# Will this change to a Trainium2 kernel pass its check?

The kernel runs 3 model parts in a row (tinystar, lstm, stablelm) on the 8 cores of one Trainium2 chip. It is written with Tile and Bass and kept as a source tree under src/, which a build step joins into one file. The check builds it, runs it in the instruction-level simulator with the race detector on, and compares the outputs with a reference. The source before the change passes.

## The change

~~~diff
--- a/src/common/order.py
+++ b/src/common/order.py
@@ -1,11 +1,11 @@
 from concourse import mybir
 from src.common.types import BANK_F32, F32, P
+SYNC = mybir.DependencyInfo(mybir.DependencyClass.Sync, mybir.DependencyReason.DATA)
 HAND = {mybir.EngineType.PE, mybir.EngineType.Activation, mybir.EngineType.DVE}
 def by_hand(tc, engines=HAND):
     return tc.manual_schedule(engines=engines)
 def after(tc, later, earlier, why):
-    sync = mybir.DependencyInfo(mybir.DependencyClass.Sync, mybir.DependencyReason.DATA)
-    tc.add_manual_dep(later.ins, earlier.ins.name, sync, reason=why)
+    tc.add_manual_dep(later.ins, earlier.ins.name, SYNC, reason=why)
 def keep_warm(env, bank, count):
     scratch = env.arena.bank(bank, [P, BANK_F32], F32, "warm")
     for _ in range(count):
--- a/src/common/stream.py
+++ b/src/common/stream.py
@@ -1,20 +1,27 @@
-RING = 8
+from src.common.order import SYNC
+RING, DEPTH = 2, 3
 class Stream:
     def __init__(self, env):
-        self.env, self.count = env, 0
+        self.env, self.count, self.gate = env, 0, None
         self.ring = [env.tc.alloc_semaphore(f"stream{i}") for i in range(RING)]
-    def issue(self, loads, limit=None):
-        for n, (tile, parts) in enumerate(loads, 1):
+    def hold(self, inst):
+        self.gate = inst
+    def issue(self, loads):
+        for tile, parts in loads:
+            pieces = [piece for part in parts for piece in cut(*part)]
             sem = self.ring[self.count % RING]
             self.count += 1
-            with self.env.tc.tile_critical(done={(sem, 16 * sum(cuts for _, _, cuts in parts)): [tile]}):
-                for part, source, cuts in parts:
-                    size = part.shape[1] // cuts
-                    for i in range(cuts):
-                        at = slice(i * size, (i + 1) * size)
-                        self.env.nc.sync.dma_start(out=part[:, at], in_=source[:, at]).then_inc(sem, 16)
-            if n == limit:
-                return
+            with self.env.tc.tile_critical(done={(sem, 16 * len(pieces)): [tile]}):
+                if self.gate is not None:
+                    self.env.tc.add_manual_dep(self.env.tc.active_crit_inst, self.gate.ins.name, SYNC, reason="stream hold")
+                    self.gate = None
+                for n, (out, source) in enumerate(pieces):
+                    if n >= DEPTH:
+                        self.env.nc.sync.wait_ge(sem, 16 * (n - DEPTH + 1))
+                    self.env.nc.sync.dma_start(out=out, in_=source).then_inc(sem, 16)
+def cut(part, source, cuts):
+    size = part.shape[1] // cuts
+    return [(part[:, i * size : (i + 1) * size], source[:, i * size : (i + 1) * size]) for i in range(cuts)]
 def blocks(source):
     return source.rearrange("(k p) n -> p k n", p=128)
 
--- a/src/lstm/layer.py
+++ b/src/lstm/layer.py
@@ -34,10 +34,12 @@
         return lambda k: self.trail[:, k, (i - 1) * c.SEQS : i * c.SEQS]
     def open_pair(self, m):
         self.gates = Gates(self.env, self.w, m)
-    def drive(self, m):
-        self.gates.drive(self.x, range(4))
-    def step(self, i):
-        state = advance(self.env, self.gates.recur(i, self.state(i)), self.cell)
+    def drive(self, **which):
+        return self.gates.drive(self.x, **which)
+    def recur(self, i):
+        return self.gates.recur(i, self.state(i))
+    def step(self, i, gates=None):
+        state = advance(self.env, gates or self.recur(i), self.cell)
         self.env.exchange.gather(self.trail[:, :, i * c.SEQS : (i + 1) * c.SEQS], state[:])
     def whole(self, j, banks):
         return WholeBlock(self.env, self.w, j, banks)
--- a/src/lstm/step.py
+++ b/src/lstm/step.py
@@ -8,14 +8,20 @@
         for i, acc in enumerate(self.acc):
             env.nc.tensor.matmul(acc[:], lhsT=w.gates[:], rhs=w.pick[:, 2 * i : 2 * i + 2, :], start=True, stop=True)
     def add(self, out, lhs, rhs):
-        self.env.nc.tensor.matmul(out, lhsT=lhs, rhs=rhs, start=False, stop=True, skip_group_check=True)
-    def drive(self, x, gates):
-        for g in gates:
+        return self.env.nc.tensor.matmul(out, lhsT=lhs, rhs=rhs, start=False, stop=True, skip_group_check=True)
+    def drive(self, x, steps=2, first=0):
+        if steps == 2:
+            runs = [(x[h][:, slot : slot + n], slice(at * c.CHUNK, (at + n) * c.CHUNK)) for h, slot, n, at in c.runs(3 * self.pair, 3)]
+        else:
+            runs = []
+            for at, n in ((0, 64), (64, 32)) if not first else ((96, 32), (128, 64)):
+                (h, slot, _, _), off = c.runs(3 * self.pair + at // c.CHUNK, 1)[0], at % c.CHUNK
+                runs.append((x[h][:, slot : slot + 1, :, off : off + n], slice(at, at + n)))
+        for g in range(4):
             for k in range(c.KB):
-                for half, slot, n, before in c.runs(3 * self.pair, 3):
-                    cols = slice(before * c.CHUNK, (before + n) * c.CHUNK)
-                    src = x[half][:, slot : slot + n, k % c.X_BLOCKS, :]
-                    self.add(self.acc[g // 2][:, g % 2, cols], self.w.w_in[:, k, g, :], src)
+                for src, cols in runs:
+                    last = self.add(self.acc[g // 2][:, g % 2, cols], self.w.w_in[:, k, g, :], src[:, :, k % c.X_BLOCKS, :])
+        return last
     def recur(self, i, state):
         cols = slice((i % 2) * c.SEQS, (i % 2 + 1) * c.SEQS)
         for g in range(4):
--- a/src/schedule.py
+++ b/src/schedule.py
@@ -33,18 +33,21 @@
 def tokens(env, tiny, lstm, stable, ins, homes):
     w, stream = tiny.w, env.stream
     tiny.begin(ins)
-    for loads in (w[0].attention_loads, w[0].up_loads, w[0].down_loads, w[1].attention_loads):
+    stream.issue(w[0].query_loads())
+    stream.hold(tiny.project(0))
+    for loads in (w[0].out_loads, w[0].up_loads, w[0].down_loads, w[1].query_loads, w[1].out_loads):
         stream.issue(loads())
-    tiny.attention(0)
+    tiny.attend(0)
     lstm.begin()
     stable.begin()
     stream.issue(w[1].up_loads())
     tiny.mlp_up(0)
     stream.issue(w[1].down_loads())
     tiny.mlp_down(0)
+    stream.hold(tiny.project(1))
     stream.issue(lstm.w.gate_loads())
     stream.issue(lstm.w.out_loads())
-    tiny.attention(1)
+    tiny.attend(1)
     env.exchange.open(lstm.shared() + stable.shared() + homes, 14)
     stream.issue(stable.w.qkv_loads())
     tiny.mlp_up(1)
@@ -52,19 +55,19 @@
 def steps(env, tiny, lstm, stable, y0, y1, outs):
     nc = env.nc
     keys = stable.keys.turn()
-    def fill(chain, budget):
-        while budget > 0:
-            cost = next(chain, None) if chain else None
+    def run(chain, spare):
+        for cost in chain:
+            if cost is None:
+                break
             if cost == "keys":
-                for _ in keys:
-                    pass
-                continue
-            if cost is None:
-                chain = None
-                cost = next(keys, None)
+                turn(1e9)
+        turn(spare)
+    def turn(spare):
+        while spare > 0:
+            cost = next(keys, None)
             if cost is None:
                 return
-            budget -= cost
+            spare -= cost
     def store_x(x):
         nc.scalar.dma_start(out=outs[1][0:P, :], in_=x[:, 0:1024])
     with by_hand(env.tc):
@@ -75,27 +78,27 @@
         store_tokens(env, y0, outs[0])
         stable.open()
         lstm.open_pair(0)
-        lstm.drive(0)
-        env.nc.scalar.preload_act_table_set("exp_and_others")
-        lstm.step(0)
-        fill(None, GAP + 1.5)
+        first = lstm.recur(0)
+        nc.scalar.preload_act_table_set("exp_and_others")
+        env.stream.hold(lstm.drive(steps=1, first=0))
+        stable.keys.begin()
+        lstm.step(0, first)
+        lstm.drive(steps=1, first=1)
+        turn(2.5)
         lstm.step(1)
         block = lstm.whole(0, (4, 5))
         block.residual(lstm.x)
         chain = stable.chain(block, store_x, lstm.trail, outs[2])
         lstm.open_pair(1)
-        lstm.drive(1)
-        fill(None, 1.5)
+        lstm.drive()
         for i in range(2, lstm_config.STEPS):
             lstm.step(i)
             if i % 2 and i + 1 < lstm_config.STEPS:
                 lstm.open_pair((i + 1) // 2)
-                lstm.drive((i + 1) // 2)
-                fill(chain, GAP - 1.0)
-            else:
-                fill(chain, GAP + 1.0)
-        for _ in range(40):
-            fill(chain, 1.0)
+                lstm.drive()
+            run(chain, 1.8)
+        for _ in range(6):
+            run(chain, 0.0)
     finish_rows(env, lstm, y1, outs[1])
 def finish_rows(env, lstm, y1, out):
     nc, arena = env.nc, env.arena
--- a/src/stablelm/attend.py
+++ b/src/stablelm/attend.py
@@ -5,16 +5,17 @@
 def scores(env, qz, kts):
     nc, arena = env.nc, env.arena
     sc = arena.tile("s.sc", [P, 2, 2, c.SEQS], F32)
+    columns = qz[:].rearrange("p h r b -> p (h r) b")
     for n, bank in enumerate(RAW_BANKS):
-        raw = arena.bank(bank, [P, PER_BANK, 2, 8], F32, "raw")
+        raw = arena.bank(bank, [P, 2, 8, PER_BANK], F32, "raw")
         for i in range(PER_BANK):
             b = n * PER_BANK + i
             for blk in range(2):
                 lhs = kts[b // c.PER][:, b % c.PER, blk, :]
-                nc.tensor.matmul(raw[:, i, blk, :], lhsT=lhs, rhs=qz[:, b].rearrange("p h r -> p (h r)"), start=True, stop=True)
+                nc.tensor.matmul(raw[:, blk, :, i], lhsT=lhs, rhs=columns[:, :, b], start=True, stop=True)
             if i % 16 == 15:
                 yield 1.0
-        picked = raw[:].rearrange("p b k (h r) -> p h k r b", h=c.HEADS)
+        picked = raw[:].rearrange("p k (h r) b -> p h k r b", h=c.HEADS)
         seqs = slice(n * PER_BANK, (n + 1) * PER_BANK)
         for h in range(c.HEADS):
             rows = slice(32 * h, 32 * h + 32)
@@ -54,7 +55,6 @@
     return p, pnew
 def turn_weights(env, p, pz):
     nc = env.nc
-    to = pz[:].rearrange("p b k h r -> p h k r b")
     for k in range(2):
         turned = env.arena.bank(5 - k, [P, 2, P], BF16, "pt")
         for r in range(2):
@@ -62,18 +62,19 @@
         for h in range(c.HEADS):
             rows = slice(32 * h, 32 * h + 32)
             if k:
-                nc.scalar.copy(to[rows, h, k], turned[rows])
+                nc.scalar.copy(pz[rows, k, h], turned[rows])
             else:
-                nc.vector.tensor_copy(to[rows, h, k], turned[rows])
+                nc.vector.tensor_copy(pz[rows, k, h], turned[rows])
 def products(env, vs, pz):
     nc, out = env.nc, []
+    columns = pz[:].rearrange("p k h r b -> p k (h r) b")
     for n in range(2):
-        acc = env.arena.bank(6 + n, [P, 64, c.HEADS, 2], F32, "pv")
+        acc = env.arena.bank(6 + n, [P, 8, 64], F32, "pv")
         for i in range(64):
             b = 64 * n + i
             for blk in range(2):
                 v = vs[b // c.PER][:, b % c.PER, blk * P : (blk + 1) * P]
-                nc.tensor.matmul(acc[:, i], lhsT=v, rhs=pz[:, b, blk].rearrange("p h r -> p (h r)"), start=blk == 0, stop=blk == 1)
+                nc.tensor.matmul(acc[:, :, i], lhsT=v, rhs=columns[:, blk, :, b], start=blk == 0, stop=blk == 1)
             if i % 16 == 15:
                 yield 1.0
         out.append(acc)
@@ -94,7 +95,7 @@
     mix = arena.tile("s.mix", [P, 2, c.SEQS], BF16)
     for n, acc in enumerate(accs):
         seqs = slice(64 * n, 64 * n + 64)
-        by_head = acc[:].rearrange("p b h r -> p h r b")
+        by_head = acc[:].rearrange("p (h r) b -> p h r b", h=c.HEADS)
         nc.scalar.copy(odd[:, :, seqs], by_head[64:128, :, 1])
         nc.vector.tensor_add(half[:, :, seqs], half[:, :, seqs], by_head[0:64, :, 0])
         for par in range(2):
--- a/src/stablelm/layer.py
+++ b/src/stablelm/layer.py
@@ -13,7 +13,7 @@
     def begin(self):
         self.w.biases()
     def open(self):
-        self.qz = self.env.arena.tile("s.qz", [P, c.SEQS, c.HEADS, 2], BF16)
+        self.qz = self.env.arena.tile("s.qz", [P, c.HEADS, 2, c.SEQS], BF16)
         self.env.nc.gpsimd.memset(self.qz[:], 0.0)
     def chain(self, block, store_x, trail, out):
         env, nc, w = self.env, self.env.nc, self.w
@@ -43,7 +43,7 @@
         self.keys.limit = c.PIECES
         yield "keys"
         sc = yield from attend.scores(env, self.qz, self.keys.kt)
-        pz = env.arena.tile("s.pz", [P, c.SEQS, 2, c.HEADS, 2], BF16)
+        pz = env.arena.tile("s.pz", [P, 2, c.HEADS, 2, c.SEQS], BF16)
         nc.gpsimd.memset(pz[:], 0.0)
         self.load_values(vs, values, c.PIECES)
         env.stream.issue(w.out_loads())
--- a/src/stablelm/load.py
+++ b/src/stablelm/load.py
@@ -42,10 +42,11 @@
         load = cache_piece(self.env, self.past, f"s.k{i % c.KEY_RING}", i)
         self.raw[i] = load[0]
         self.env.stream.issue([load])
+    def begin(self):
+        for i in range(c.KEY_RING):
+            self.load(i)
     def turn(self):
         env, nc = self.env, self.env.nc
-        for i in range(c.KEY_RING):
-            self.load(i)
         for i in range(c.PIECES):
             while i >= self.limit:
                 yield None
@@ -55,7 +56,7 @@
                 for b in range(4):
                     for blk in range(2):
                         nc.tensor.transpose(turned[:, b, blk, :], self.raw[i][:, 4 * n + b, blk * P : (blk + 1) * P], env.consts.ident[:])
-                if n % 2:
+                if (i * (c.PER // 4) + n) % 3 == 2:
                     nc.scalar.copy(kt[:, 4 * n : 4 * n + 4], turned[:])
                 else:
                     nc.vector.tensor_copy(kt[:, 4 * n : 4 * n + 4], turned[:])
--- a/src/stablelm/qkv.py
+++ b/src/stablelm/qkv.py
@@ -61,7 +61,6 @@
     return dup
 def turn_queries(env, dup, qz):
     nc = env.nc
-    to = qz[:].rearrange("p b h r -> p r h b")
     for i in range(2):
         turned = env.arena.bank(BANKS[i], [P, 2, P], BF16, "qt")
         for h in range(2):
@@ -70,7 +69,7 @@
         for r in range(2):
             rows = slice(64 * r, 64 * r + 64)
             if i:
-                nc.scalar.copy(to[rows, r, heads], turned[rows])
+                nc.scalar.copy(qz[rows, heads, r], turned[rows])
             else:
-                nc.vector.tensor_copy(to[rows, r, heads], turned[rows])
+                nc.vector.tensor_copy(qz[rows, heads, r], turned[rows])
 
--- a/src/tinystar/config.py
+++ b/src/tinystar/config.py
@@ -12,6 +12,7 @@
 GROUP = 4
 GROUPS = HEADS // GROUP
 MASK_ROW, PEAK_ROW = 64, 96
-COL = dict(g_a=(0, KB, P), b_a=(12, KB, P), b_k=(24, 1, HEAD), b_v=(26, 1, HEAD), g_m=(28, KB, P), b_m=(40, KB, P), b_up=(52, HB, P))
+COL = dict(g_a=(0, KB, P), b_a=(12, KB, P), b_k=(24, 1, HEAD), b_v=(26, 1, HEAD), g_m=(0, KB, P), b_m=(12, KB, P), b_up=(24, HB, P))
+STACKS = ("g_a", "b_a", "b_k", "b_v"), ("g_m", "b_m", "b_up")
 ROW = dict(b_q=0, b_o=32, b_down=64)
 
--- a/src/tinystar/layer.py
+++ b/src/tinystar/layer.py
@@ -30,36 +30,43 @@
     def begin(self, ins):
         env = self.env
         self.x = load_tokens(env, ins["tinystar_x"])
+        env.biases = Biases(env, ins)
         query_rows(env, self.q)
-        env.biases = Biases(env, ins)
-        env.biases.turn()
+        self.masks = triangles(env)
         env.nc.gpsimd.memset(self.v[:, :, c.HEAD :], 1.0)
-        self.masks = triangles(env)
-        key_rows(env, self.kv, self.own)
-    def attention(self, l):
+    def project(self, l):
         env, w, x, q, own, raw = self.env, self.w[l], self.x, self.q, self.own, self.raw[l]
         with by_hand(env.tc):
-            keep_warm(env, 2, 12)
-            env.nc.gpsimd.memset(q[c.PEAK_ROW : c.PEAK_ROW + 1], 0.0)
+            keep_warm(env, 2, 16)
+            if not l:
+                env.biases.turn(0)
             h = norm(env, x, w, "g_a", "b_a")
             keys_values(env, w, h, own)
             env.exchange.gather(raw[:].rearrange("e r two t -> e r (two t)"), own[0 : c.HEAD].rearrange("e two t -> e (two t)"))
             queries(env, w, h, q)
+            env.nc.gpsimd.memset(q[c.PEAK_ROW : c.PEAK_ROW + 1], 0.0)
+            if not l:
+                key_rows(env, self.kv, own)
+                env.biases.turn(1)
             env.nc.scalar.preload_act_table_set("natural_log_exp_and_others")
-            out = env.arena.tile("t.mix", [P, c.KB, P], BF16)
-            att = Attention(env, q, self.kv, own, self.masks, self.v, out)
+            self.mixed = env.arena.tile("t.mix", [P, c.KB, P], BF16)
+            self.att = Attention(env, q, self.kv, own, self.masks, self.v, self.mixed)
             for g in range(c.GROUPS):
-                att.peak_own(g)
-            keep_warm(env, 6, 6)
+                self.att.peak_own(g)
+            keep_warm(env, 6, 10)
             for half in range(2):
-                env.nc.vector.tensor_copy(self.kv[0 : c.HEAD, 0, half], raw[:, :, 0, half * c.CHUNK : (half + 1) * c.CHUNK])
+                there = env.nc.vector.tensor_copy(self.kv[0 : c.HEAD, 0, half], raw[:, :, 0, half * c.CHUNK : (half + 1) * c.CHUNK])
             turn_values(env, raw, own, self.v)
-            att.run()
-            add_product(env, x, lambda b: out[:, b, :], lambda b, cols: w.o[:, b, cols], c.KB, env.biases.row("b_o", l))
+        return there
+    def attend(self, l):
+        env, w = self.env, self.w[l]
+        with by_hand(env.tc):
+            self.att.run()
+            add_product(env, self.x, lambda b: self.mixed[:, b, :], lambda b, cols: w.o[:, b, cols], c.KB, env.biases.row("b_o", l))
     def mlp_up(self, l):
         env, w = self.env, self.w[l]
         with by_hand(env.tc):
-            keep_warm(env, 5, 14)
+            keep_warm(env, 5, 16)
             h = norm(env, self.x, w, "g_m", "b_m")
             env.nc.scalar.preload_act_table_set("gelu_apprx_tanh_and_others")
             self.hid = env.arena.tile("t.hid", [P, c.HB, P], BF16)
--- a/src/tinystar/load.py
+++ b/src/tinystar/load.py
@@ -6,7 +6,7 @@
     raw = arena.tile("t.xin", [P, c.WIDTH], BF16)
     for i in range(2):
         rows = env.ds(env.pid * c.CHUNK + i * c.TOKENS // 2, c.CHUNK)
-        nc.scalar.dma_start(out=raw[i * c.CHUNK : (i + 1) * c.CHUNK, :], in_=x_in[rows, :])
+        nc.sync.dma_start(out=raw[i * c.CHUNK : (i + 1) * c.CHUNK, :], in_=x_in[rows, :])
     x = arena.tile("t.x", [P, c.WIDTH], F32)
     nc.vector.tensor_copy(x[:], raw[:])
     return x
@@ -14,22 +14,28 @@
     def __init__(self, env, ins):
         nc, arena, self.env = env.nc, env.arena, env
         get = lambda name: ins["tinystar_" + name]
-        self.stack = arena.tile("t.stack", [P, P], BF16)
-        nc.gpsimd.memset(self.stack[:], 0.0)
-        for name, (at, n, width) in c.COL.items():
-            rows = get(name).rearrange("l (n p) -> (l n) p", p=width)
-            nc.scalar.dma_start(out=self.stack[at : at + c.LAYERS * n, 0:width], in_=rows)
         self.rows = arena.tile("t.rows", [P, c.LAYERS, c.WIDTH], BF16)
-        for name, at in c.ROW.items():
-            nc.scalar.dma_start(out=self.rows[at : at + 1], in_=get(name).unsqueeze(0))
-        self.cols = arena.tile("t.cols", [P, P], F32)
-    def turn(self):
+        self.stacks, self.cols = [], []
+        for i, names in enumerate(c.STACKS):
+            stack = arena.tile(f"t.stack{i}", [P, P], BF16)
+            nc.gpsimd.memset(stack[:], 0.0)
+            for name in names:
+                at, n, width = c.COL[name]
+                rows = get(name).rearrange("l (n p) -> (l n) p", p=width)
+                nc.scalar.dma_start(out=stack[at : at + c.LAYERS * n, 0:width], in_=rows)
+            self.stacks.append(stack)
+            self.cols.append(arena.tile(f"t.cols{i}", [P, P], F32))
+            for name in ("b_q", "b_o") if i == 0 else ("b_down",):
+                at = c.ROW[name]
+                nc.scalar.dma_start(out=self.rows[at : at + 1], in_=get(name).unsqueeze(0))
+    def turn(self, i):
         turned = self.env.arena.bank(7, [P, P], BF16, "cols")
-        self.env.nc.tensor.transpose(turned[:], self.stack[:], self.env.consts.ident[:])
-        self.env.nc.vector.tensor_copy(self.cols[:], turned[:])
+        self.env.nc.tensor.transpose(turned[:], self.stacks[i][:], self.env.consts.ident[:])
+        self.env.nc.vector.tensor_copy(self.cols[i][:], turned[:])
     def col(self, name, l):
         at, n, width = c.COL[name]
-        return self.cols[0:width, at + l * n : at + (l + 1) * n]
+        cols = next(t for t, names in zip(self.cols, c.STACKS) if name in names)
+        return cols[0:width, at + l * n : at + (l + 1) * n]
     def row(self, name, l):
         at = slice(c.ROW[name], c.ROW[name] + 1)
         return self.rows[at, l], self.env.consts.ones[at]
@@ -37,24 +43,26 @@
     def __init__(self, env, ins, l):
         self.env, self.l = env, l
         self.source = lambda name: ins["tinystar_" + name][l]
-    def attention_loads(self):
+    def query_loads(self):
         arena, w, l = self.env.arena, self.source, self.l
         self.kv = arena.tile(f"t.wkv{l}", [P, 2, c.KB, c.HEAD], BF16)
         yield self.kv, [(self.kv[:, i], blocks(w(name)), 1) for i, name in enumerate(("w_k", "w_v"))]
         self.q = arena.tile(f"t.wq{l}", [P, c.KB, c.WIDTH], BF16)
-        yield self.q, [(self.q[:], blocks(w("w_q")), 6)]
+        yield self.q, [(self.q[:], blocks(w("w_q")), 3)]
+    def out_loads(self):
+        arena, w, l = self.env.arena, self.source, self.l
         self.o = arena.tile(f"t.wo{l}", [P, c.KB, c.WIDTH], BF16)
-        yield self.o, [(self.o[:], blocks(w("w_o")), 6)]
+        yield self.o, [(self.o[:], blocks(w("w_o")), 3)]
     def up_loads(self):
         self.up = []
         for i in range(c.PIECES):
             t = self.env.arena.tile(f"t.wup{self.l}.{i}", [P, c.HIDDEN], BF16)
             self.up.append(t)
-            yield t, [(t[:], self.source("w_up")[i * P : (i + 1) * P, :], 3)]
+            yield t, [(t[:], self.source("w_up")[i * P : (i + 1) * P, :], 2)]
     def down_loads(self):
         self.down, n = [], c.DOWN_BLOCKS * P
         for i in range(c.PIECES):
             t = self.env.arena.tile(f"t.wdown{self.l}.{i}", [P, c.DOWN_BLOCKS, c.WIDTH], BF16)
             self.down.append(t)
-            yield t, [(t[:], blocks(self.source("w_down")[i * n : (i + 1) * n, :]), 4)]
+            yield t, [(t[:], blocks(self.source("w_down")[i * n : (i + 1) * n, :]), 2)]
 
--- a/src/tinystar/plan.py
+++ b/src/tinystar/plan.py
@@ -19,8 +19,10 @@
         Region("t.raw0", 8 * 256 * 2, "begin", "t0.att"),
         Region("t.raw1", 8 * 256 * 2, "begin", "t1.att"),
         Region("t.rows", c.LAYERS * c.WIDTH * 2, "begin", "t1.down"),
-        Region("t.cols", 128 * 4, "begin", "t1.down"),
-        Region("t.stack", 128 * 2, "begin", "begin"),
+        Region("t.cols0", 128 * 4, "begin", "t1.down"),
+        Region("t.cols1", 128 * 4, "begin", "t1.down"),
+        Region("t.stack0", 128 * 2, "begin", "begin"),
+        Region("t.stack1", 128 * 2, "begin", "begin"),
         Region("t.out", c.WIDTH * 2, "hand", "early"),
     ]
     out += [Region(f"t.p{i}", 1024, "begin", "t1.att") for i in range(6)]
~~~

## Review

The change rewrites the weight stream with a ring of 2 semaphores and mid-stream waits, moves stack tiles and PSUM layouts. Which files does src/ hold, and where might the memory plan and the arena lie?

~~~text
$ wc -l src/*
    1 src/NAME
  206 src/build.py
   56 src/common/arena.py
   27 src/common/consts.py
   12 src/common/env.py
   33 src/common/exchange.py
   36 src/common/norm.py
   12 src/common/order.py
   19 src/common/stream.py
   10 src/common/types.py
   19 src/lstm/config.py
   48 src/lstm/layer.py
   45 src/lstm/load.py
   51 src/lstm/output.py
   25 src/lstm/plan.py
   40 src/lstm/step.py
   11 src/main.py
  122 src/schedule.py
  102 src/stablelm/attend.py
   14 src/stablelm/config.py
   76 src/stablelm/layer.py
   66 src/stablelm/load.py
   38 src/stablelm/plan.py
   75 src/stablelm/qkv.py
  139 src/tinystar/attend.py
   16 src/tinystar/config.py
   74 src/tinystar/layer.py
   59 src/tinystar/load.py
   39 src/tinystar/masks.py
   14 src/tinystar/mlp.py
   38 src/tinystar/plan.py
   38 src/tinystar/project.py
 1561 total
~~~

The listing gave src/common/arena.py 56 lines. How does the arena place regions and banks?

~~~text
$ cat -n src/common/arena.py | sed -n '1,56p'
1	import random
2	from dataclasses import dataclass
3	from src.common.types import BANK_BYTES
4	SBUF_BYTES = 182 * 1024
5	ALIGN = 64
6	TRIES = 20000
7	@dataclass(frozen=True)
8	class Region:
9	    name: str
10	    bytes: int
11	    first: str
12	    last: str
13	def first_fit(order):
14	    placed, where = [], {}
15	    for name, size, first, last in order:
16	        offset = 0
17	        for lo, hi in sorted((o, o + s) for o, s, b, e in placed if b <= last and first <= e):
18	            if offset + size <= lo:
19	                break
20	            offset = max(offset, hi)
21	        placed.append((offset, size, first, last))
22	        where[name] = offset
23	    return where, max(o + s for o, s, _, _ in placed)
24	def layout(regions, stages, limit):
25	    at = {s: n for n, s in enumerate(stages)}
26	    order = [(r.name, -(-r.bytes // ALIGN) * ALIGN, at[r.first], at[r.last]) for r in regions]
27	    assert len({r[0] for r in order}) == len(order), "arena: a region is listed twice"
28	    order.sort(key=lambda r: (-r[3], r[2], -r[1]))
29	    where, high = first_fit(order)
30	    rand = random.Random(0)
31	    for _ in range(TRIES):
32	        if high <= limit:
33	            return where
34	        other = order[:]
35	        other.insert(rand.randrange(len(other)), other.pop(rand.randrange(len(other))))
36	        there, top = first_fit(other)
37	        if top <= high:
38	            order, where, high = other, there, top
39	    raise ValueError(f"arena: the plan needs {high} bytes, {limit} are there")
40	class Arena:
41	    def __init__(self, tc, stack, regions, stages):
42	        self.tc, self.nc = tc, tc.nc
43	        self.regions = {r.name: r for r in regions}
44	        self.where = layout(regions, stages, SBUF_BYTES)
45	        self.sbuf = stack.enter_context(tc.sbuf_pool(name="arena", bufs=1))
46	        self.psum = stack.enter_context(tc.psum_pool(name="banks", bufs=1))
47	    def tile(self, name, shape, dtype):
48	        size = dtype_bytes(dtype)
49	        for n in shape[1:]:
50	            size *= n
51	        assert size <= self.regions[name].bytes, f"{name}: {size} bytes asked, {self.regions[name].bytes} planned"
52	        return self.sbuf.tile(list(shape), dtype, name=name.replace(".", "_"), tag=name, offset=self.where[name])
53	    def bank(self, first, shape, dtype, name="acc"):
54	        return self.psum.tile(list(shape), dtype, name=f"{name}_b{first}", tag=f"bank{first}", offset=first * BANK_BYTES)
55	def dtype_bytes(dtype):
56	    return {"bfloat16": 2, "float32": 4, "int32": 4, "uint32": 4}[str(dtype).split(".")[-1]]
~~~

The arena places each region by first fit over stage intervals and opens tiles at fixed offsets. The first and the last stage of a region, such as the t.stack of the diff, together bound which regions may share its bytes. Which stages does the tinystar plan give the stack, the weights and the others?

~~~text
$ cat -n src/tinystar/plan.py | sed -n '1,38p'
1	from src.common.arena import Region
2	from src.tinystar import config as c
3	def regions():
4	    out = [
5	        Region("t.x", c.WIDTH * 4, "begin", "t1.down"),
6	        Region("t.xin", c.WIDTH * 2, "begin", "t0.att"),
7	        Region("t.hat", c.WIDTH * 2, "begin", "t1.up"),
8	        Region("t.h", c.WIDTH * 2, "begin", "t1.up"),
9	        Region("t.q", c.HEADS * 128 * 2, "begin", "t1.att"),
10	        Region("t.own", 2 * 128 * 2, "begin", "t1.att"),
11	        Region("t.v", 10 * 128 * 2, "begin", "t1.att"),
12	        Region("t.mix", c.WIDTH * 2, "begin", "t1.att"),
13	        Region("t.hid", c.HIDDEN * 2, "t0.up", "t1.down"),
14	        Region("t.which", 16 * 64 * 4, "begin", "begin"),
15	        Region("t.inv0", 2048, "begin", "t1.att"),
16	        Region("t.inv1", 2048, "begin", "t1.att"),
17	        Region("t.tri", 2 * 64 * 2, "begin", "t1.att"),
18	        Region("t.kv", 8 * 128 * 2, "begin", "t1.att"),
19	        Region("t.raw0", 8 * 256 * 2, "begin", "t0.att"),
20	        Region("t.raw1", 8 * 256 * 2, "begin", "t1.att"),
21	        Region("t.rows", c.LAYERS * c.WIDTH * 2, "begin", "t1.down"),
22	        Region("t.cols", 128 * 4, "begin", "t1.down"),
23	        Region("t.stack", 128 * 2, "begin", "begin"),
24	        Region("t.out", c.WIDTH * 2, "hand", "early"),
25	    ]
26	    out += [Region(f"t.p{i}", 1024, "begin", "t1.att") for i in range(6)]
27	    att = [("begin", "t0.att"), ("begin", "t1.att")]
28	    up = [("begin", "t0.up"), ("t0.up", "t1.up")]
29	    down = [("begin", "t0.down"), ("t0.down", "t1.down")]
30	    for l in range(c.LAYERS):
31	        out += [
32	            Region(f"t.wq{l}", c.KB * c.WIDTH * 2, *att[l]),
33	            Region(f"t.wkv{l}", c.KB * 2 * c.HEAD * 2, *att[l]),
34	            Region(f"t.wo{l}", c.KB * c.WIDTH * 2, *att[l]),
35	        ]
36	        out += [Region(f"t.wup{l}.{i}", c.HIDDEN * 2, *up[l]) for i in range(c.PIECES)]
37	        out += [Region(f"t.wdown{l}.{i}", c.DOWN_BLOCKS * c.WIDTH * 2, *down[l]) for i in range(c.PIECES)]
38	    return out
~~~

The stack reads move from begin into project(0), and the t.stack region ends at begin, so a region first alive at t0.att could share its bytes; t0.up is the earliest start after begin that this plan shows. The hazard of a wait in the middle of a load needs a load of more than three pieces. Which loads in src/ does each module hand to the stream, with which cuts and parts?

~~~text
$ grep -rnE 'yield [a-z_.]+, \[|return [a-z_.]+, \[|stream\.issue|_loads|cache_piece|limit|blocks\(' src
src/tinystar/load.py:40:    def attention_loads(self):
src/tinystar/load.py:43:        yield self.kv, [(self.kv[:, i], blocks(w(name)), 1) for i, name in enumerate(("w_k", "w_v"))]
src/tinystar/load.py:45:        yield self.q, [(self.q[:], blocks(w("w_q")), 6)]
src/tinystar/load.py:47:        yield self.o, [(self.o[:], blocks(w("w_o")), 6)]
src/tinystar/load.py:48:    def up_loads(self):
src/tinystar/load.py:53:            yield t, [(t[:], self.source("w_up")[i * P : (i + 1) * P, :], 3)]
src/tinystar/load.py:54:    def down_loads(self):
src/tinystar/load.py:59:            yield t, [(t[:], blocks(self.source("w_down")[i * n : (i + 1) * n, :]), 4)]
src/schedule.py:36:    for loads in (w[0].attention_loads, w[0].up_loads, w[0].down_loads, w[1].attention_loads):
src/schedule.py:37:        stream.issue(loads())
src/schedule.py:41:    stream.issue(w[1].up_loads())
src/schedule.py:43:    stream.issue(w[1].down_loads())
src/schedule.py:45:    stream.issue(lstm.w.gate_loads())
src/schedule.py:46:    stream.issue(lstm.w.out_loads())
src/schedule.py:49:    stream.issue(stable.w.qkv_loads())
src/schedule.py:102:    env.stream.issue(lstm.slice_loads())
src/common/arena.py:24:def layout(regions, stages, limit):
src/common/arena.py:32:        if high <= limit:
src/common/arena.py:39:    raise ValueError(f"arena: the plan needs {high} bytes, {limit} are there")
src/common/stream.py:6:    def issue(self, loads, limit=None):
src/common/stream.py:16:            if n == limit:
src/common/stream.py:18:def blocks(source):
src/lstm/output.py:37:        yield self.w_o, [(self.w_o[:], blocks(ins["lstm_w_o"][:, at]), 1)]
src/lstm/output.py:39:        yield self.row, [(self.row[:], ins["lstm_b_o"][at].rearrange("(n p) -> n p", n=1), 1)]
src/lstm/output.py:42:        yield self.x, [(self.x[:, i], src, 1) for i, src in enumerate(mine)]
src/lstm/layer.py:44:    def slice_loads(self):
src/lstm/load.py:22:    def gate_loads(self):
src/lstm/load.py:26:            yield t, [(t[:, :, i, :], blocks(self.ins[name][:, self.gate_cols(gate)]), 1) for i, gate in enumerate(c.GATES)]
src/lstm/load.py:27:    def out_loads(self):
src/lstm/load.py:29:        yield self.w_o, [(self.w_o[:], blocks(self.ins["lstm_w_o"]), 8)]
src/stablelm/layer.py:4:from src.stablelm.load import Keys, Weights, cache_piece
src/stablelm/layer.py:43:        self.keys.limit = c.PIECES
src/stablelm/layer.py:49:        env.stream.issue(w.out_loads())
src/stablelm/layer.py:74:            load = cache_piece(self.env, self.ins["stablelm_v_past"], f"s.v{i}", i)
src/stablelm/layer.py:76:            self.env.stream.issue([load])
src/stablelm/load.py:26:    def qkv_loads(self):
src/stablelm/load.py:28:        yield self.qkv, [(self.qkv[:, :, i, :], blocks(self.ins[f"stablelm_w_{n}"]), 4) for i, n in enumerate("qkv")]
src/stablelm/load.py:29:    def out_loads(self):
src/stablelm/load.py:31:        yield self.o, [(self.o[:], blocks(self.ins["stablelm_w_o"]), 4)]
src/stablelm/load.py:32:def cache_piece(env, past, name, i):
(45 lines in all)
~~~

In src/, lstm out_loads has 8 cuts, qkv_loads 4 cuts in each of 3 parts and stablelm out_loads 4, so mid-load waits do arise. The stream now waits inside a critical section, and a wait for 16 inside a run of loads in flight may be met by shares of several loads. What do the pages in docs/ say on critical sections, semaphore races and waits that different increments can meet?

~~~text
$ grep -rnE '[Ss]emaphore race|sem.*race|race.*sem|tile_critical|partial|out of order' docs
(library or docs, not printed)
~~~

The grep pointed to lines 118 to 140 of docs/trainium-docs/programming-models/02-tile.md for critical sections. How does the page count a done semaphore and order a wait inside the body?

~~~text
$ cat -n docs/trainium-docs/programming-models/02-tile.md | sed -n '112,182p'
(library or docs, not printed)
~~~

Line 157 of the page says that, for a semaphore listed under done=, Tile raises the body's own wait_ge by the count at entry and lets the body increment it only after the section before has reached its count (item 7 exempts increments from other cores), so sections that share a ring semaphore are ordered by Tile. The hazard of the mid-load wait on a shared semaphore is decided by how the simulator sees increments of several loads. What names and rules does the library give for its semaphore race detector?

~~~text
$ grep -rnE '[Ss]emaphore ?[Rr]ace|SemRace|SemaphoreRace|race_detect|RaceDetect' lib/concourse
(library or docs, not printed)
~~~

The grep pointed to line 42 of lib/concourse/race_detector.pyi. What does its stub say of the conditions for a semaphore race?

~~~text
$ cat -n lib/concourse/race_detector.pyi | sed -n '1,75p'
(library or docs, not printed)
~~~

The stub names SemaphoreRace without conditions. The open point is a wait below the full count while three loads on one queue are in flight on one semaphore. What do the pages say of DMAs that share a semaphore and of completion order on one queue?

~~~text
$ grep -rnE 'SemaphoreRace|same semaphore|share a semaphore|one semaphore|complete in order|completion order|in any order|FIFO order|per-queue order|several DMAs' docs
(library or docs, not printed)
~~~

The grep pointed to line 152 of docs/trainium-docs/engines/05-dma-engines.md, on two loads in flight on one semaphore, with a wait that may pass early. How does the page complete this rule?

~~~text
$ cat -n docs/trainium-docs/engines/05-dma-engines.md | sed -n '140,162p'
(library or docs, not printed)
~~~

Line 152 of docs/trainium-docs/engines/05-dma-engines.md warns that such a wait may pass before the earlier load has landed; only pacing uses it here, since the tile waits for the full count. The change moves key_rows behind the gather and queries, while t.which ends its plan at begin. What does src/tinystar/masks.py write and read in query_rows, triangles and key_rows, and on which engines?

~~~text
$ cat -n src/tinystar/masks.py | sed -n '1,39p'
1	import numpy as np
2	from src.common.consts import NEVER, diagonal
3	from src.common.types import ALU, BF16, F32, P
4	from src.tinystar import config as c
5	def triangles(env):
6	    nc = env.nc
7	    both = env.arena.tile("t.tri", [P, 2, c.CHUNK], BF16)
8	    nc.gpsimd.memset(both[:], 0.0)
9	    for i in range(2):
10	        half = slice(i * c.CHUNK, (i + 1) * c.CHUNK)
11	        diagonal(nc, both[half, 0, :], ALU.is_ge, NEVER)
12	        diagonal(nc, both[half, 1, :], ALU.is_ge, NEVER, sign=-1)
13	    return both[:, 0, :], both[:, 1, :]
14	def query_rows(env, q):
15	    nc = env.nc
16	    step = np.zeros((2 * c.CHUNKS, 1), np.float32)
17	    step[c.CHUNKS :] = NEVER
18	    table = nc.inline_tensor(step, name="chunk_step")
19	    seen = env.small([c.CHUNKS, 2], F32, "seen")
20	    for i, start in enumerate((c.CHUNKS - env.pid, c.CHUNKS // 2 - env.pid)):
21	        nc.scalar.dma_start(out=seen[:, i : i + 1], in_=table[env.ds(start, c.CHUNKS), :])
22	    nc.gpsimd.memset(q[c.MASK_ROW:P, :, :], 0.0)
23	    for i in range(2):
24	        half = q[c.MASK_ROW : c.MASK_ROW + c.CHUNKS, :, i * c.CHUNK : (i + 1) * c.CHUNK]
25	        nc.vector.tensor_copy(half, seen[:, i : i + 1].unsqueeze(2).broadcast_to([c.CHUNKS, c.HEADS, c.CHUNK]))
26	def key_rows(env, kv, own):
27	    nc = env.nc
28	    which = env.arena.tile("t.which", [c.CHUNKS, 2, 8, c.CHUNK], F32)
29	    nc.gpsimd.memset(which[:], 1.0)
30	    for half, base in ((0, 0), (1, -c.CHUNKS // 2)):
31	        nc.gpsimd.affine_select(
32	            out=which[:, half], in_=which[:, half], pattern=[[-1, 8], [0, c.CHUNK]],
33	            compare_op=ALU.is_equal, fill=0.0, base=base, channel_multiplier=1,
34	        )
35	    nc.gpsimd.memset(kv[c.MASK_ROW : P, 0], 0.0)
36	    nc.vector.tensor_copy(kv[c.MASK_ROW : c.MASK_ROW + c.CHUNKS, 0], which[:])
37	    nc.gpsimd.memset(kv[c.PEAK_ROW : c.PEAK_ROW + 1, 0], 1.0)
38	    nc.gpsimd.memset(own[c.MASK_ROW : P, 0, :], 0.0)
39	    nc.gpsimd.memset(own[c.PEAK_ROW : c.PEAK_ROW + 1, 0, :], 1.0)
~~~

In masks.py, key_rows writes rows of kv and own on gpsimd and DVE. The bytes of the new stacks and of the keys depend on the other plans. From which stages do the stablelm regions live, s.k and s.stack among them?

~~~text
$ cat -n src/stablelm/plan.py | sed -n '1,38p'
1	from src.common.arena import Region
2	from src.stablelm import config as c
3	def regions():
4	    piece = c.PER * 256 * 2
5	    out = [
6	        Region("s.wqkv", c.KB * 3 * c.SHARD * 2, "t1.up", "early"),
7	        Region("s.wo", c.KB * c.SHARD * 2, "values", "end"),
8	        Region("s.rows", 3 * c.SHARD * 2, "begin", "early"),
9	        Region("s.stack", 128 * 2, "begin", "begin"),
10	        Region("s.cols", 32 * 4, "begin", "early"),
11	        Region("s.turn", 2 * c.TURN * 4, "begin", "early"),
12	        Region("s.x", c.WIDTH * 2, "early", "end"),
13	        Region("s.hat", c.HALF * 2, "early", "early"),
14	        Region("s.h", c.KB * c.SEQS * 2, "early", "early"),
15	        Region("s.qk", 2 * c.SHARD * 4, "early", "early"),
16	        Region("s.prod", c.SHARD * 4, "early", "early"),
17	        Region("s.by0", 2 * 128 * 4, "early", "early"),
18	        Region("s.by1", 2 * 128 * 4, "early", "early"),
19	        Region("s.val", c.SHARD * 4, "early", "values"),
20	        Region("s.qdup", 2 * c.SHARD * 2, "early", "early"),
21	        Region("s.qz", c.SEQS * 8 * 2, "hand", "scores"),
22	        Region("s.pz", c.SEQS * 16 * 2, "scores", "values"),
23	        Region("s.sc", c.RES * c.SEQS * 4, "scores", "scores"),
24	        Region("s.e", c.RES * c.SEQS * 4, "scores", "values"),
25	        Region("s.p", c.RES * c.SEQS * 2, "scores", "values"),
26	        Region("s.new", c.SHARD * 4, "values", "values"),
27	        Region("s.half", c.HEADS * c.SEQS * 4, "values", "values"),
28	        Region("s.odd", c.HEADS * c.SEQS * 4, "values", "values"),
29	        Region("s.mix", 2 * c.SEQS * 2, "values", "values"),
30	        Region("s.all", 16 * c.SEQS * 2, "t1.up", "end"),
31	        Region("s.y", c.SHARD * 2, "values", "end"),
32	        Region("s.res", c.SHARD * 2, "early", "end"),
33	    ]
34	    out += [Region(f"s.k{i}", piece, "t1.down", "scores") for i in range(c.KEY_RING)]
35	    since = lambda i: next(stage for stage, n in c.KEYS_BY if i < n)
36	    out += [Region(f"s.kt{i}", piece, since(i), "scores") for i in range(c.PIECES)]
37	    out += [Region(f"s.v{i}", piece, "scores" if i < c.EARLY_VALUES else "values", "values") for i in range(c.PIECES)]
38	    return out
~~~

The stub showed no line that says how a wait is matched to unordered increments, so that point stays open. The wait below the full count weighs most. Does the check report it on the changed kernel?

## Verdict

1. Stream.issue now waits in the body: for piece n from 3 on, wait_ge(sem, 16*(n-2)) precedes the next load. lstm out_loads has 8 cuts, qkv_loads 3 parts of 4, stablelm out_loads 4.
2. Before, only the full count of a section was awaited, through done=. For a semaphore listed under done=, Tile raises the body's wait_ge by the count at entry, and this core's increments come only after the section before has reached its count (02-tile.md, line 157), so RING = 2 alone is ordered.
3. Within a section nothing orders pieces 0, 1 and 2. The first wait, for 16, can be met by shares of any of them; 05-dma-engines.md, line 152, names this case. No tile is read on that count, so values hold, but the detector likely reports the wait. The stub does not show its rule, so this is open and weighs most.
4. stack1 and t.which end at begin. Both are last used in project(0), traced before w[1].up_loads, lstm.begin and stable.begin; lstm/plan.py was not read and the new placement was not computed, so memory is open.
5. Holds: project(0), project(1) and the first drive are traced before the loads that wait on them; no cycle was seen, but the SP order was not computed.
6. The reshaped qz, pz, raw and acc index alike in the diff.

Forecast: semaphore race.

## The check

~~~text
tile_stack_tinystar_lstm_stablelm.py: 30 modules, 1423 lines
E   concourse.bass_interp.WorkerRaceCondition: Worker process crashed during simulation: 1 (exit code 1), 2 (exit code 1), 3 (exit code 1), 4 (exit code 1), 5 (exit code 1), 6 (exit code 1), 7 (exit code 1), 8 (exit code 1)
E   Worker 1 raised bass_rust.SemaphoreRace: SP (I-11068) waits for semaphore $101 stream0 >= 528, which can be met by SP (I-1355) (incremented it to 528) and also by SP (I-1357) (incremented it to 560): on hardware the wait may pass after either.
E   (The other workers' errors are in this exception's `raised`, and on stderr.)
1 failed
~~~

## Finding the cause

The check raised SemaphoreRace: SP waits for stream0 at 528, which I-1355 and I-1357 can both meet. Which lines of the changed src/common/stream.py set that wait, the semaphore of each piece and the done count?

~~~text
$ cat -n src/common/stream.py | sed -n '1,27p'
1	from src.common.order import SYNC
2	RING, DEPTH = 2, 3
3	class Stream:
4	    def __init__(self, env):
5	        self.env, self.count, self.gate = env, 0, None
6	        self.ring = [env.tc.alloc_semaphore(f"stream{i}") for i in range(RING)]
7	    def hold(self, inst):
8	        self.gate = inst
9	    def issue(self, loads):
10	        for tile, parts in loads:
11	            pieces = [piece for part in parts for piece in cut(*part)]
12	            sem = self.ring[self.count % RING]
13	            self.count += 1
14	            with self.env.tc.tile_critical(done={(sem, 16 * len(pieces)): [tile]}):
15	                if self.gate is not None:
16	                    self.env.tc.add_manual_dep(self.env.tc.active_crit_inst, self.gate.ins.name, SYNC, reason="stream hold")
17	                    self.gate = None
18	                for n, (out, source) in enumerate(pieces):
19	                    if n >= DEPTH:
20	                        self.env.nc.sync.wait_ge(sem, 16 * (n - DEPTH + 1))
21	                    self.env.nc.sync.dma_start(out=out, in_=source).then_inc(sem, 16)
22	def cut(part, source, cuts):
23	    size = part.shape[1] // cuts
24	    return [(part[:, i * size : (i + 1) * size], source[:, i * size : (i + 1) * size]) for i in range(cuts)]
25	def blocks(source):
26	    return source.rearrange("(k p) n -> p k n", p=128)
~~~

The first load with more than three pieces in the order of src/schedule.py is likely one of lstm. How many tiles and parts does gate_loads yield in src/lstm/load.py?

~~~text
$ cat -n src/lstm/load.py | sed -n '1,45p'
1	from src.common.stream import blocks
2	from src.common.types import ALU, BF16, F32, P
3	from src.lstm import config as c
4	class Weights:
5	    def __init__(self, env, ins):
6	        self.env, self.ins = env, ins
7	    def gate_cols(self, gate):
8	        return self.env.ds(self.env.pid * P + gate * c.HIDDEN, P)
9	    def biases(self):
10	        nc, arena = self.env.nc, self.env.arena
11	        self.gates = arena.tile("l.gates", [4, P], BF16)
12	        for i, gate in enumerate(c.GATES):
13	            nc.gpsimd.dma_start(out=self.gates[i : i + 1, :], in_=self.ins["lstm_b_in"][self.gate_cols(gate)].rearrange("(n p) -> n p", n=1))
14	        self.pick = arena.tile("l.pick", [4, 4, c.PAIR], BF16)
15	        nc.gpsimd.memset(self.pick[:], 1.0)
16	        nc.gpsimd.affine_select(
17	            out=self.pick[:], in_=self.pick[:], pattern=[[-1, 4], [0, c.PAIR]], compare_op=ALU.is_equal,
18	            fill=0.0, base=0, channel_multiplier=1,
19	        )
20	        self.rows = arena.tile("l.rows", [1, c.HIDDEN], BF16)
21	        nc.gpsimd.dma_start(out=self.rows[:], in_=self.ins["lstm_b_o"].rearrange("(n p) -> n p", n=1))
22	    def gate_loads(self):
23	        self.w_back = self.env.arena.tile("l.wback", [P, c.KB, 4, P], BF16)
24	        self.w_in = self.env.arena.tile("l.win", [P, c.KB, 4, P], BF16)
25	        for t, name in ((self.w_back, "lstm_w_back"), (self.w_in, "lstm_w_in")):
26	            yield t, [(t[:, :, i, :], blocks(self.ins[name][:, self.gate_cols(gate)]), 1) for i, gate in enumerate(c.GATES)]
27	    def out_loads(self):
28	        self.w_o = self.env.arena.tile("l.wo", [P, c.KB, c.HIDDEN], BF16)
29	        yield self.w_o, [(self.w_o[:], blocks(self.ins["lstm_w_o"]), 8)]
30	def first_state(env, ins):
31	    nc, arena, eye = env.nc, env.arena, env.consts.ident[0 : c.SEQS, 0 : c.SEQS]
32	    raw = arena.tile("l.h0raw", [c.SEQS, c.HIDDEN], BF16)
33	    nc.gpsimd.dma_start(out=raw[:], in_=ins["lstm_h0"])
34	    state = arena.tile("l.h0", [P, c.KB, c.SEQS], BF16)
35	    turned = arena.bank(7, [P, c.KB, c.SEQS], BF16, "h0")
36	    for k in range(c.KB):
37	        nc.tensor.transpose(turned[:, k, :], raw[:, k * P : (k + 1) * P], eye)
38	    nc.vector.tensor_copy(state[:], turned[:])
39	    own = arena.tile("l.c0raw", [c.SEQS, P], BF16)
40	    nc.gpsimd.dma_start(out=own[:], in_=ins["lstm_c0"])
41	    cell = arena.tile("l.cell", [P, c.SEQS], F32)
42	    turned = arena.bank(6, [P, c.SEQS], BF16, "c0")
43	    nc.tensor.transpose(turned[:], own[:], eye)
44	    nc.vector.tensor_copy(cell[:], turned[:])
45	    return state, cell
~~~

The message gives only worker 1. Do the lines of check.log on the semaphore race name other semaphores, values or instructions for the other workers?

~~~text
$ grep -rnE 'SemaphoreRace|waits for semaphore|stream[0-9]' check.log
31:bass_rust.SemaphoreRace: SP (I-11068) waits for semaphore $101 stream0 >= 528, which can be met by SP (I-1355) (incremented it to 528) and also by SP (I-1357) (incremented it to 560): on hardware the wait may pass after either.
45:bass_rust.SemaphoreRace: SP (I-11068) waits for semaphore $101 stream0 >= 528, which can be met by SP (I-1355) (incremented it to 528) and also by SP (I-1357) (incremented it to 560): on hardware the wait may pass after either.
59:bass_rust.SemaphoreRace: SP (I-11068) waits for semaphore $101 stream0 >= 528, which can be met by SP (I-1355) (incremented it to 528) and also by SP (I-1357) (incremented it to 560): on hardware the wait may pass after either.
73:bass_rust.SemaphoreRace: SP (I-11068) waits for semaphore $101 stream0 >= 528, which can be met by SP (I-1355) (incremented it to 528) and also by SP (I-1357) (incremented it to 560): on hardware the wait may pass after either.
87:bass_rust.SemaphoreRace: SP (I-11068) waits for semaphore $101 stream0 >= 528, which can be met by SP (I-1355) (incremented it to 528) and also by SP (I-1357) (incremented it to 560): on hardware the wait may pass after either.
101:bass_rust.SemaphoreRace: SP (I-11068) waits for semaphore $101 stream0 >= 528, which can be met by SP (I-1355) (incremented it to 528) and also by SP (I-1357) (incremented it to 560): on hardware the wait may pass after either.
115:bass_rust.SemaphoreRace: SP (I-11068) waits for semaphore $101 stream0 >= 528, which can be met by SP (I-1355) (incremented it to 528) and also by SP (I-1357) (incremented it to 560): on hardware the wait may pass after either.
129:bass_rust.SemaphoreRace: SP (I-11068) waits for semaphore $101 stream0 >= 528, which can be met by SP (I-1355) (incremented it to 528) and also by SP (I-1357) (incremented it to 560): on hardware the wait may pass after either.
144:E   Worker 1 raised bass_rust.SemaphoreRace: SP (I-11068) waits for semaphore $101 stream0 >= 528, which can be met by SP (I-1355) (incremented it to 528) and also by SP (I-1357) (incremented it to 560): on hardware the wait may pass after either.
~~~

The lines show one semaphore for all pieces of a section, gate_loads with 4 parts, and eight traces in check.log that name the same wait at stream0 528. The patch gives each of the three places in flight a semaphore of its own. Does the check accept these waits?

The message names an SP wait for stream0 >= 528 that the pieces reaching 528 and 560 can both meet. In stream.py line 12 a section takes one semaphore, line 21 adds 16 to it for each piece, and line 20 waits for 16 * (n - DEPTH + 1) with three pieces in flight. Before gate_loads, stream0 has counted 2 + 3 + 6 * 2 + 3 + 6 * 2 = 32 pieces, or 512. The first tile of gate_loads, w_back, has 4 parts (load.py lines 25 and 26), so piece 3 waits for 512 + 16 = 528 while pieces 0, 1 and 2 lead to 528, 544 and 560. Nothing orders them, so the wait does not show which one has landed. Line 20, new in the change, set it off.

~~~diff
--- a/src/common/stream.py
+++ b/src/common/stream.py
@@ -3,21 +3,23 @@
 class Stream:
     def __init__(self, env):
         self.env, self.count, self.gate = env, 0, None
-        self.ring = [env.tc.alloc_semaphore(f"stream{i}") for i in range(RING)]
+        self.ring = [[env.tc.alloc_semaphore(f"stream{i}_{n}") for n in range(DEPTH)] for i in range(RING)]
     def hold(self, inst):
         self.gate = inst
     def issue(self, loads):
         for tile, parts in loads:
             pieces = [piece for part in parts for piece in cut(*part)]
-            sem = self.ring[self.count % RING]
+            sems = self.ring[self.count % RING]
             self.count += 1
-            with self.env.tc.tile_critical(done={(sem, 16 * len(pieces)): [tile]}):
+            done = {(sem, 16 * len(pieces[n::DEPTH])): [tile] for n, sem in enumerate(sems[: len(pieces)])}
+            with self.env.tc.tile_critical(done=done):
                 if self.gate is not None:
                     self.env.tc.add_manual_dep(self.env.tc.active_crit_inst, self.gate.ins.name, SYNC, reason="stream hold")
                     self.gate = None
                 for n, (out, source) in enumerate(pieces):
+                    sem = sems[n % DEPTH]
                     if n >= DEPTH:
-                        self.env.nc.sync.wait_ge(sem, 16 * (n - DEPTH + 1))
+                        self.env.nc.sync.wait_ge(sem, 16 * (n // DEPTH))
                     self.env.nc.sync.dma_start(out=out, in_=source).then_inc(sem, 16)
 def cut(part, source, cuts):
     size = part.shape[1] // cuts
~~~

The race on stream0 likely goes away, since piece n waits on the semaphore of piece n - 3 alone, which has no other piece in flight, and the tile is finished when each used semaphore has its count. The check likely passes; a later fault that the early stop hid remains possible.

~~~text
tile_stack_tinystar_lstm_stablelm.py: 30 modules, 1425 lines
Relative error of output 0 in the simulator: 4.519e-03
Relative error of output 1 in the simulator: 4.793e-03
Relative error of output 2 in the simulator: 5.906e-03
1 passed
~~~

The fix was run again with one part left out at a time (lines of the changed kernel):
- src/common/stream.py:6: needed; without it: E   TypeError: 'bass_rust.SemaphoreHandle' object is not subscriptable
- src/common/stream.py:12: needed; without it: E   NameError: name 'sems' is not defined
- src/common/stream.py:14: needed; without it: E   UnboundLocalError: cannot access local variable 'sem' where it is not associated with a value
- src/common/stream.py:19: needed; without it: E   NameError: name 'sem' is not defined
- src/common/stream.py:20: needed; without it: E   concourse.bass_interp.DeadlockException: Deadlock detected!

## Why

Before the change, src/common/stream.py already counted all pieces of a section on one semaphore, but awaited only the full count. The change added line 20: from the fourth piece on, SP first waits for 16 * (n - DEPTH + 1) on that shared semaphore. In trace order w_back of gate_loads is the first tile with more than three pieces. There the check raised SemaphoreRace: stream0 >= 528 could be met by I-1355 (to 528) and by I-1357 (to 560). With a semaphore for each of the three places and waits of 16 * (n // DEPTH), the check passed. The runs with one part left out ended in Python errors or a deadlock. In these runs a wait for part of the count of several unordered loads on one semaphore failed; full counts alone, or one load in flight per semaphore, held.

Read before the verdict: src/common/arena.py:1-56, src/tinystar/plan.py:1-38, docs/trainium-docs/programming-models/02-tile.md:112-182, lib/concourse/race_detector.pyi:1-75, docs/trainium-docs/engines/05-dma-engines.md:140-162, src/tinystar/masks.py:1-39, src/stablelm/plan.py:1-38.
